# Will this change to a Trainium2 kernel pass its check?

The kernel runs 3 model parts in a row (pythia, gemma, granited) on the 8 cores of one Trainium2 chip. It is written with Tile and Bass and kept as a source tree under src/, which a build step joins into one file. The check builds it, runs it in the instruction-level simulator with the race detector on, and compares the outputs with a reference. The source before the change passes.

## The change

~~~diff
--- a/src/common/arena.py
+++ b/src/common/arena.py
@@ -9,7 +9,9 @@
 G = HA + 20 * KB
 RECV = G + 18 * KB
 RING = RECV + 10 * KB
-RING_END = 191 * KB
+G2 = 173 * KB
+RING_END = G2
+END = G2 + 18 * KB
 class Arena:
     def __init__(self, tc, stack):
         self.sbuf = stack.enter_context(tc.sbuf_pool(name="arena", bufs=1))
--- a/src/common/exchange.py
+++ b/src/common/exchange.py
@@ -1,32 +1,28 @@
-from src.common import arena
-from src.common.env import BF16, GROUPS, P
-def gather(env, out, src, pattern, stream=None, **sizes):
-    with env.tc.collective(replica_groups=GROUPS, shared_outs=[out], sems=1, stream=stream) as cc:
-        (recv,) = cc.sems
-        inc = cc.remote_dma_broadcast_einops(out, src, remote_sem=recv, repeat=pattern, sizes=sizes)
-        cc.wait_inc(recv, inc, acquire=[out])
-def scatter(env, out, src, pattern, stream=None, **sizes):
-    with env.tc.collective(replica_groups=GROUPS, shared_outs=[out], sems=1, stream=stream) as cc:
-        (recv,) = cc.sems
-        inc = cc.remote_dma_broadcast_einops(out, src, remote_sem=recv, rearrange=pattern, sizes=sizes)
-        cc.wait_inc(recv, inc, acquire=[out])
-def to_owners(env, part, stream):
-    recv = env.arena.sb("recv", list(part.shape), BF16, arena.RECV)
-    scatter(env, recv[:], part[:], "R (S p) a c -> S (R p) a c", stream)
-    return recv
+from src.common.env import GROUPS
 class Round:
-    def __init__(self, env, stream, outs):
-        self.env, self.outs, self.turn = env, outs, 0
-        self.opened = env.tc.collective(replica_groups=GROUPS, shared_outs=[o[:] for o in outs], sems=len(outs), stream=stream)
-    def __enter__(self):
+    def __init__(self, env, stream, outs, count):
+        self.turn, self.sent = 0, {}
+        self.opened = env.tc.collective(replica_groups=GROUPS, shared_outs=[o[:] for o in outs], sems=count, stream=stream)
         self.cc = self.opened.__enter__()
-        return self
-    def __exit__(self, *what):
-        return self.opened.__exit__(*what)
-    def gather(self, src, pattern):
-        out, sem = self.outs[self.turn], self.cc.sems[self.turn]
+    def close(self):
+        self.opened.__exit__(None, None, None)
+    def _send(self, out, src, **how):
+        sem = self.cc.sems[self.turn]
+        inc = self.cc.remote_dma_broadcast_einops(out, src, remote_sem=sem, **how)
+        self.sent[self.turn] = (sem, inc, out)
         self.turn += 1
-        inc = self.cc.remote_dma_broadcast_einops(out[:], src, remote_sem=sem, repeat=pattern)
-        self.cc.wait_inc(sem, inc, acquire=[out[:]])
-        return out
+        return self.turn - 1
+    def gather(self, out, src, pattern):
+        return self._send(out, src, repeat=pattern)
+    def scatter(self, out, src, pattern):
+        return self._send(out, src, rearrange=pattern)
+    def arrive(self, turn, block=False):
+        sem, inc, out = self.sent.pop(turn)
+        self.cc.wait_inc(sem, inc, acquire=[out], block_collective=block)
+def gather(env, out, src, pattern, stream):
+    one = Round(env, stream, [out], 1)
+    one.arrive(one.gather(out, src, pattern))
+    one.close()
+def to_owners(ex, recv, part):
+    ex.arrive(ex.scatter(recv[:], part[:], "R (S p) a c -> S (R p) a c"))
 
--- a/src/common/order.py
+++ b/src/common/order.py
@@ -5,11 +5,9 @@
     for gen in gens:
         for _ in gen:
             pass
-def weave(main, *fills, after=None):
+def weave(main, *fills):
     for n, _ in enumerate(main):
         for gen, at, every in fills:
             if n >= at and (n - at) % every == 0:
                 step(gen)
-        if after:
-            after(n)
 
--- a/src/common/owner.py
+++ b/src/common/owner.py
@@ -6,6 +6,7 @@
 BF_AT = [at + 2560 for at in KEEP_AT]
 SQ_AT, T_AT, H_AT, R_AT = (arena.X + 7680 + n for n in (0, 1280, 3840, 5120))
 ROWS_AT = [arena.X + 13312, arena.X + 18432]
+LAST_ROWS_AT = [arena.RECV, arena.RECV + 5120]
 def sum_tokens(env, recv):
     tiles = recv.shape[2] // P
     pieces = []
@@ -13,7 +14,7 @@
         ps = env.state["att"].next("own_sum", [P, n, TOKENS])
         for j in range(n):
             for a in range(2):
-                env.stream.mark = env.nc.tensor.matmul(ps[:, j, 16 * a : 16 * a + 16], lhsT=recv[:, a, P * (lo + j) : P * (lo + j + 1)], rhs=env.consts.token[:], start=True, stop=True)
+                env.nc.tensor.matmul(ps[:, j, 16 * a : 16 * a + 16], lhsT=recv[:, a, P * (lo + j) : P * (lo + j + 1)], rhs=env.consts.token[:], start=True, stop=True)
         pieces.append((ps, lo, n))
     return pieces
 def squares(env, pieces, tiles):
@@ -33,9 +34,9 @@
     return r.unsqueeze(1).to_broadcast([P, n, TOKENS])
 def over_tokens(cols, n):
     return cols.unsqueeze(2).to_broadcast([P, n, TOKENS])
-def rows(env, half, y):
+def rows(env, y, at):
     tiles = y.shape[1]
-    out = env.arena.sb("own_rows", [TOKENS, tiles, P], BF16, ROWS_AT[half])
+    out = env.arena.sb("own_rows", [TOKENS, tiles, P], BF16, at)
     for lo in range(0, tiles, 8):
         n = min(8, tiles - lo)
         ps = env.state["tp"].next("own_rows_t", [TOKENS, n, P], BF16)
@@ -44,8 +45,8 @@
         env.nc.vector.tensor_copy(out=out[:, lo : lo + n, :], in_=ps[:])
         yield
     return out
-def publish(env, half, y, dest):
-    mine = yield from rows(env, half, y)
+def publish(env, half, y, dest, at):
+    mine = yield from rows(env, y, at)
     width = y.shape[1] * P
     every = env.nc.dram_tensor(f"all_{dest.name}{half}", [CORES, TOKENS, width], BF16)
     exchange.gather(env, every[:, :, :], mine[:].rearrange("t k p -> t (k p)"), "R t c -> S R t c", "out")
--- a/src/common/stream.py
+++ b/src/common/stream.py
@@ -1,8 +1,6 @@
 from dataclasses import dataclass
-from concourse import mybir
 from src.common import arena
 from src.common.env import BF16, P
-SYNC = mybir.DependencyInfo(mybir.DependencyClass.Sync, mybir.DependencyReason.DATA)
 @dataclass
 class Load:
     name: str
@@ -11,7 +9,7 @@
     width: int
     pieces: object
     inner: int = 1
-    cut: int = 0
+    run: int = 0
 class Weight:
     def __init__(self, load):
         self.load, self.pages = load, []
@@ -24,14 +22,11 @@
         self.env = env
         self.free = [(arena.RING, arena.RING_END)]
         self.queue, self.held = [], {}
-        self.paced = False
-        self.mark = None
     def add(self, loads):
         for load in loads:
             self.held[load.name] = Weight(load)
             self.queue += [(load, lo) for lo in range(0, load.rows, load.per)]
-        if not self.paced:
-            self.pump()
+        self.pump()
     def give(self, base, end):
         merged = []
         for a, b in sorted(self.free + [(base, end)]):
@@ -40,10 +35,8 @@
             else:
                 merged.append((a, b))
         self.free = merged
-    def tick(self, pages=1):
-        self.pump(pages, self.mark)
-    def pump(self, pages=None, after=None):
-        while self.queue and pages != 0:
+    def pump(self):
+        while self.queue:
             load, lo = self.queue[0]
             hi = min(load.rows, lo + load.per)
             shape = [P, hi - lo, load.width]
@@ -52,17 +45,13 @@
             if at is None:
                 return
             self.queue.pop(0)
-            pages = pages and pages - 1
             self.free = [(a + size if a == at else a, b) for a, b in self.free if (a, b) != (at, at + size)]
             tile = self.env.arena.sb(f"w_{load.name}_{lo}", shape, BF16, at)
             self.held[load.name].pages.append((tile, at, size))
-            step = load.cut or hi - lo
-            for k in range(lo, hi, step):
-                for part, src in load.pieces(tile[:, k - lo : min(hi, k + step) - lo], k, min(hi, k + step)):
-                    dma = self.env.nc.sync.dma_start(out=part, in_=src)
-                    if after:
-                        self.env.tc.add_manual_dep(dma.ins, after.ins.name, SYNC, reason="pace")
-                        after = None
+            for part, src in load.pieces(tile[:], lo, hi):
+                run = load.run or part.shape[-1]
+                for n in range(0, part.shape[-1], run):
+                    self.env.nc.sync.dma_start(out=part[..., n : min(n + run, part.shape[-1])], in_=src[..., n : min(n + run, part.shape[-1])])
     def get(self, name):
         w = self.held[name]
         assert len(w.pages) == -(-w.load.rows // w.load.per), (name, len(w.pages), self.queue[:1], self.free)
@@ -71,8 +60,7 @@
         for name in names:
             for _, at, size in self.held.pop(name).pages:
                 self.give(at, at + size)
-        if not self.paced:
-            self.pump()
+        self.pump()
 def rows_of(src):
     return lambda t, lo, hi: [(t, src[:, lo:hi])]
 
--- a/src/gemma/config.py
+++ b/src/gemma/config.py
@@ -1,9 +1,9 @@
-from src.common.arena import G, HA, NT, X
+from src.common.arena import G2, HA, NT, X
 T, D, HD, FF = 512, 2304, 256, 1152
 KT = D // 128
 EPS = 1e-6
 SCALE, CAP = 0.0625, 50.0
-HT_AT = [G, G + 9216]
+RUN = 256
 QKT_AT = HA
 V_AT = HA + 4096
 MIXT_AT = HA + 6144
@@ -14,7 +14,7 @@
 HID_AT = HA
 GELU_AT = [HA + 18432, HA + 19456]
 ROT_RAW_AT = [X + 20 * 1024, X + 21 * 1024]
-PART_AT = [NT, NT + 10240]
+PART_AT = {"gm_part": [NT, NT + 10240], "gm_down": [G2, G2 + 9216]}
 EIGHT = ("core_a", "core_b", "hbm")
 SHARD = {
     "gemma_w_q": (None, EIGHT),
--- a/src/gemma/mlp.py
+++ b/src/gemma/mlp.py
@@ -4,22 +4,22 @@
 CHUNK = 384
 TILES = CHUNK // P
 def o_loads(env):
-    return [Load("gemma_o", 2, 1, c.D, rows_of(env.ins["gemma_w_o"].rearrange("(k p) n -> p k n", p=P)))]
+    return [Load("gemma_o", 2, 1, c.D, rows_of(env.ins["gemma_w_o"].rearrange("(k p) n -> p k n", p=P)), run=c.RUN)]
 def mlp_loads(env):
     def cols(name, s, k, n):
         src = env.ins[name][:, s * n : (s + 1) * n].rearrange("(k p) n -> p k n", p=P)
-        return Load(f"{name}{s}", k, k // 3, n, rows_of(src))
+        return Load(f"{name}{s}", k, k // 3, n, rows_of(src), run=c.RUN if n > CHUNK else 0)
     pairs = [cols(name, s, c.KT, CHUNK) for s in range(c.FF // CHUNK) for name in ("gemma_w_gate", "gemma_w_up")]
     return pairs + [cols("gemma_w_down", s, c.FF // P, 2 * CHUNK) for s in range(c.D // CHUNK // 2)]
 def rows_out(env, half, name, kt, lhs, rhs, done=lambda s: None):
     nc, st = env.nc, env.state
-    part = st["gm"][f"part{half}"] = env.arena.sb(f"{name}{half}", [P, 2, c.D], BF16, c.PART_AT[half])
+    part = st["gm"][f"part{half}"] = env.arena.sb(f"{name}{half}", [P, 2, c.D], BF16, c.PART_AT[name][half])
     for s in range(c.D // CHUNK):
         for a in range(2):
             toks = slice(P * (2 * half + a), P * (2 * half + a) + P)
             acc = st["acc"].next(name, [P, CHUNK])
             for k in range(kt):
-                env.stream.mark = nc.tensor.matmul(acc[:], lhsT=lhs(k, toks), rhs=rhs(k, s), start=k == 0, stop=k == kt - 1)
+                nc.tensor.matmul(acc[:], lhsT=lhs(k, toks), rhs=rhs(k, s), start=k == 0, stop=k == kt - 1)
             copy = nc.scalar.copy if a else nc.vector.tensor_copy
             copy(out=part[:, a, s * CHUNK : (s + 1) * CHUNK], in_=acc[:])
             if a and half:
@@ -42,7 +42,7 @@
         for j, name in enumerate(names):
             w = env.stream.get(name)
             for k in range(c.KT):
-                env.stream.mark = nc.tensor.matmul(acc[:, j], lhsT=w.at(k, slice(m * P, m * P + P)), rhs=toks[:, k], start=k == 0, stop=k == c.KT - 1)
+                nc.tensor.matmul(acc[:, j], lhsT=w.at(k, slice(m * P, m * P + P)), rhs=toks[:, k], start=k == 0, stop=k == c.KT - 1)
             if j == 0:
                 yield
         g = a.sb("gm_gelu", [P, 256], BF16, c.GELU_AT[m % 2])
--- a/src/gemma/owner.py
+++ b/src/gemma/owner.py
@@ -1,7 +1,14 @@
-from src.common import exchange, owner
+from src.common import arena, exchange, owner
 from src.common.env import ALU, BF16, CORES, F32, P
 from src.gemma import config as c
-def spread(env, half, x, gain):
+def open_round(env, name, width, at, stream):
+    gm = env.state["gm"]
+    recv = env.state["recv"] = env.arena.sb("recv", [P, 2, width], BF16, arena.RECV)
+    gm[name] = [env.arena.sb(f"{name}{half}", [P, CORES, c.KT, owner.TOKENS], BF16, at + 9216 * half) for half in range(2)]
+    env.state["ex"] = exchange.Round(env, stream, [recv, *gm[name]], 4)
+def arrive(env, block=False):
+    env.state["ex"].arrive(env.state["gm"].pop("sent"), block)
+def spread(env, x, gain, into):
     nc, a, gm = env.nc, env.arena, env.state["gm"]
     sq = owner.squares(env, [(x, 0, c.KT)], c.KT)
     yield
@@ -10,14 +17,12 @@
     nc.vector.tensor_tensor(out=t[:], in0=x, in1=owner.over_tiles(r, c.KT), op=ALU.mult)
     h = a.sb("own_h", [P, c.KT, owner.TOKENS], BF16, owner.H_AT)
     nc.vector.tensor_tensor(out=h[:], in0=t[:], in1=owner.over_tokens(gm[gain], c.KT), op=ALU.mult)
-    every = a.sb(f"h_t{half}", [P, CORES, c.KT, owner.TOKENS], BF16, c.HT_AT[half])
-    exchange.gather(env, every[:], h[:], "R f k t -> S f R k t", half)
-    return every
+    gm["sent"] = env.state["ex"].gather(into[:], h[:], "R f k t -> S f R k t")
 def add_normed(env, half, x, gain, out):
     nc, gm = env.nc, env.state["gm"]
-    recv = exchange.to_owners(env, gm[f"part{half}"], half)
+    exchange.to_owners(env.state["ex"], env.state["recv"], gm[f"part{half}"])
     yield
-    pieces = owner.sum_tokens(env, recv)
+    pieces = owner.sum_tokens(env, env.state["recv"])
     sq = owner.squares(env, pieces, c.KT)
     yield
     r = owner.token_rstd(env, sq, c.EPS)
@@ -27,13 +32,12 @@
     nc.vector.tensor_tensor(out=t[:], in0=t[:], in1=owner.over_tokens(gm[gain], c.KT), op=ALU.mult)
     nc.vector.tensor_tensor(out=out, in0=x, in1=t[:], op=ALU.add)
 def enter(env, half):
-    gm = env.state["gm"]
-    gm.setdefault("h", {})[half] = yield from spread(env, half, env.state[f"y0{half}"][:, 0 : c.KT], "g_a")
+    yield from spread(env, env.state[f"y0{half}"][:, 0 : c.KT], "g_a", env.state["gm"]["h"][half])
 def middle(env, half):
     gm = env.state["gm"]
     x2 = gm[f"x2{half}"] = env.arena.sb(f"x2{half}", [P, c.KT, owner.TOKENS], F32, owner.KEEP_AT[half])
     yield from add_normed(env, half, env.state[f"y0{half}"][:, 0 : c.KT], "g_a2", x2[:])
-    gm.setdefault("h2", {})[half] = yield from spread(env, half, x2[:], "g_m")
+    yield from spread(env, x2[:], "g_m", gm["h2"][half])
 def leave(env, half):
     y = env.state[f"y1{half}"] = env.arena.sb(f"y1{half}", [P, c.KT, owner.TOKENS], BF16, owner.BF_AT[half])
     yield from add_normed(env, half, env.state["gm"][f"x2{half}"][:], "g_m2", y[:])
--- a/src/gemma/qkv.py
+++ b/src/gemma/qkv.py
@@ -14,7 +14,7 @@
     acc = env.state["acc"].next("gm_qkv", [P, 2, 256])
     for m in range(2):
         for k in range(c.KT):
-            env.stream.mark = nc.tensor.matmul(acc[:, m], lhsT=w.at(k, slice(m * P, m * P + P)), rhs=toks[:, k], start=k == 0, stop=k == c.KT - 1)
+            nc.tensor.matmul(acc[:, m], lhsT=w.at(k, slice(m * P, m * P + P)), rhs=toks[:, k], start=k == 0, stop=k == c.KT - 1)
         yield acc
     if half == 1:
         env.stream.done(name)
--- a/src/granited/config.py
+++ b/src/granited/config.py
@@ -1,15 +1,16 @@
-from src.common.arena import G, HA, NT
+from src.common.arena import G2, HA, NT, X
 LAYERS, B, D, HEADS, HD, PAST, FF = 3, 32, 2048, 4, 64, 256, 512
 KT = D // 128
 OWN = KT // 8
 EPS = 1e-5
 SCALE = 0.125
 RESIDUAL = 0.5
-CUT = 2048
-ENTRY_AT = NT
-ROUND_AT = [NT + 4096, NT + 11264]
-KT_AT = [G, G + 8192]
-SMALL_AT, SMALL_END = HA + 9216, HA + 20480
+RUN = 256
+ENTRY_AT = NT + 16384
+ROUND_AT = [G2, G2 + 7168]
+KT_AT = [HA + 9216, HA]
+X0_AT = HA + 17408
+SMALL_AT, SMALL_END = X + 13312, X + 23552
 EIGHT = ("core_a", "core_b", "hbm")
 SHARD = {
     "granited_w_q": (None, None, EIGHT),
--- a/src/granited/layers.py
+++ b/src/granited/layers.py
@@ -10,17 +10,18 @@
             fill()
             order.step(keys, turns)
         between(layer)
-        with residual.open_round(env, layer) as ex:
-            key, value = attention.queries(env, layer, feats)
-            mix = attention.run(env, layer, key, value)
-            residual.add(env, mlp.attention_out(env, layer, ex, mix, wait), c.RESIDUAL)
-            feats = residual.share(env, ex, (layer, "g_m"))
-            wait(2)
-            residual.add(env, mlp.run(env, layer, ex, feats, lambda: wait(2)), c.RESIDUAL / 2)
-            if layer < last:
-                feats = residual.share(env, ex, (layer + 1, "g_a"))
-                wait()
-            order.finish(keys)
-            if layer == last:
-                residual.store(env, ex)
+        ex = residual.open_round(env, layer)
+        key, value = attention.queries(env, layer, feats)
+        mix = attention.run(env, layer, key, value)
+        residual.add(env, mlp.attention_out(env, layer, ex, mix, wait), c.RESIDUAL)
+        feats = residual.share(env, ex, (layer, "g_m"))
+        wait(2)
+        residual.add(env, mlp.run(env, layer, ex, feats, lambda: wait(2)), c.RESIDUAL / 2)
+        if layer < last:
+            feats = residual.share(env, ex, (layer + 1, "g_a"))
+            wait()
+        order.finish(keys)
+        if layer == last:
+            residual.store(env, ex)
+        ex.close()
 
--- a/src/granited/mlp.py
+++ b/src/granited/mlp.py
@@ -8,10 +8,10 @@
     tiles = CORES * n
     for m in range(c.OWN):
         for k in range(tiles):
-            env.stream.mark = nc.tensor.matmul(acc[:, m, :], lhsT=w.at(k, slice(m * P, m * P + P)), rhs=every[:, k // n, k % n, :], start=k == 0, stop=k == tiles - 1)
+            nc.tensor.matmul(acc[:, m, :], lhsT=w.at(k, slice(m * P, m * P + P)), rhs=every[:, k // n, k % n, :], start=k == 0, stop=k == tiles - 1)
     return acc
 def attention_out(env, layer, ex, mix, fill):
-    every = ex.gather(mix[:], "R f k t -> S f R k t")
+    every = ex.share(mix, "R f k t -> S f R k t")
     fill()
     acc = own_columns(env, "gr_o", weights.get(env, layer, "w_o"), every)
     weights.done(env, layer, "w_o")
@@ -37,7 +37,7 @@
     nc.vector.tensor_tensor(out=u[:], in0=u[:], in1=g[:], op=ALU.mult)
     hid = tile("hid", [P, n, c.B], BF16)
     nc.vector.scalar_tensor_tensor(out=hid[:], in0=t[:], scalar=1.0, in1=u[:], op0=ALU.add, op1=ALU.mult)
-    every = ex.gather(hid[:], "R f k t -> S f R k t")
+    every = ex.share(hid, "R f k t -> S f R k t")
     fill()
     out = own_columns(env, "gr_down", weights.get(env, layer, "w_down"), every)
     weights.done(env, layer, "w_down")
--- a/src/granited/residual.py
+++ b/src/granited/residual.py
@@ -1,5 +1,5 @@
 from concourse import bass
-from src.common import exchange, norm
+from src.common import arena, exchange, norm
 from src.common.env import ACT, ALU, BF16, CORES, F32, P
 from src.granited import config as c
 class Feats:
@@ -9,18 +9,31 @@
     nc, a, st = env.nc, env.arena, env.state["gr"]
     own = st["small"].tile("entry", [P, c.KT, 16], BF16)
     nc.vector.tensor_copy(out=own[:], in_=env.state["y10"][:, 0 : c.KT, 0:16])
-    every = a.sb("gr_entry", [P, CORES, c.KT, 16], BF16, c.ENTRY_AT)
-    exchange.gather(env, every[:], own[:], "R f k t -> S f R k t", "g0")
+    every, ex = env.state["entry"], env.state["ex"]
+    sent = ex.gather(every[:], own[:], "R f k t -> S f R k t")
     yield
-    raw = st["small"].tile("x0", [P, c.KT, 2, 16], BF16)
+    ex.arrive(sent, block=True)
+    raw = a.sb("gr_x0", [P, c.KT, 2, 16], BF16, c.X0_AT)
     nc.vector.tensor_copy(out=raw[:], in_=every[:, 0:2].rearrange("f r k p -> f k r p"))
-    gained = st["small"].tile("x0g", [P, c.KT, c.B], BF16)
+    gained = a.sb("gr_x0g", [P, c.KT, c.B], BF16, c.X0_AT + 1024)
     flat = raw[:].rearrange("f k r p -> f k (r p)")
     nc.vector.tensor_tensor(out=gained[:], in0=flat, in1=st["cols"][:, 0 : c.KT].unsqueeze(2).to_broadcast([P, c.KT, c.B]), op=ALU.mult)
     from_all = st["x"] = st["small"].tile("x", [P, c.OWN, c.B], F32)
     pid = nc.vector.partition_id()
     nc.vector.tensor_copy(out=from_all[:], in_=flat[:, bass.ds(pid * c.OWN, c.OWN), :])
     st["entry"] = Feats(lambda k: gained[:, k, :], flat)
+class LayerRound(exchange.Round):
+    def __init__(self, env, stream, outs, count):
+        super().__init__(env, stream, outs, count)
+        self.outs = iter(outs)
+    def share(self, src, pattern):
+        out = next(self.outs)
+        self.arrive(self.gather(out[:], src[:], pattern))
+        return out
+def open_entry(env):
+    recv = env.state["recv"] = env.arena.sb("recv", [P, 2, 2304], BF16, arena.RECV)
+    every = env.state["entry"] = env.arena.sb("gr_entry", [P, CORES, c.KT, 16], BF16, c.ENTRY_AT)
+    env.state["ex"] = exchange.Round(env, "c", [recv, every], 3)
 def open_round(env, layer):
     last = layer == c.LAYERS - 1
     shapes = [(2,), (2, c.OWN), (c.FF // P,), (c.OWN,) if last else (2, c.OWN)]
@@ -28,7 +41,7 @@
     for n, shape in enumerate(shapes):
         outs.append(env.arena.sb(f"gr_all{n}", [P, CORES, *shape, c.B], BF16, at))
         at += 2048 if n else 1024
-    return exchange.Round(env, f"g{layer % 2}", outs)
+    return LayerRound(env, f"g{layer % 2}", outs, 4)
 def add(env, acc, scale):
     st = env.state["gr"]
     env.nc.vector.scalar_tensor_tensor(out=st["x"][:], in0=acc[:], scalar=scale, in1=st["x"][:], op0=ALU.mult, op1=ALU.add)
@@ -39,7 +52,7 @@
     for j in range(c.OWN):
         nc.vector.tensor_scalar_mul(out=pay[:, 0, j, :], in0=st["x"][:, j, :], scalar1=st["cols"][:, at + j : at + j + 1])
     nc.scalar.copy(out=pay[:, 1], in_=st["x"][:])
-    every = ex.gather(pay[:], "R f g k t -> S f R g k t")
+    every = ex.share(pay, "R f g k t -> S f R g k t")
     return Feats(lambda k: every[:, k // c.OWN, 0, k % c.OWN, :], every[:, :, 1])
 def squares(env, feats):
     sq = env.state["gr"]["small"].tile("sq", [P, c.KT, c.B], BF16)
@@ -59,7 +72,7 @@
     nc, a, st = env.nc, env.arena, env.state["gr"]
     xb = st["small"].tile("xb", [P, c.OWN, c.B], BF16)
     nc.vector.tensor_copy(out=xb[:], in_=st["x"][:])
-    every = ex.gather(xb[:], "R f k t -> S f R k t")
+    every = ex.share(xb, "R f k t -> S f R k t")
     rows = a.sb("gr_rows", [c.B, c.KT, P], BF16, c.ENTRY_AT)
     for h in range(2):
         ps = env.state["tp"].next("gr_rows_t", [c.B, 8, P], BF16)
--- a/src/granited/weights.py
+++ b/src/granited/weights.py
@@ -7,7 +7,7 @@
     rows = lambda ap: ap.rearrange("(k p) n -> p k n", p=P)
     def one(name, src, per, inner=1):
         _, n, width = src.shape
-        return Load(f"gr{layer}_{name}", n, per, width, rows_of(src), inner=inner, cut=max(1, c.CUT // (2 * width)))
+        return Load(f"gr{layer}_{name}", n, per, width, rows_of(src), inner=inner, run=c.RUN)
     def cache(name):
         return one(name, get(name)[:, 0].rearrange("b (s h) e -> s b (h e)", h=2), 16)
     down = get("w_down").rearrange("(r p m) n -> p r (m n)", p=P, m=4)
--- a/src/pythia/owner.py
+++ b/src/pythia/owner.py
@@ -18,10 +18,11 @@
     x = env.state[f"py_res{half}"] = env.arena.sb(f"xof{half}", [P, c.KT, owner.TOKENS], F32, owner.KEEP_AT[half])
     nc.vector.tensor_tensor(out=x[:], in0=ps[:], in1=owner.over_tokens(env.state["py"]["out_bias"][:], c.KT), op=ALU.add)
 def run(env, half):
+    ex = env.state["ex"]
     x = env.state[f"py_res{half}"]
     y = env.state[f"y0{half}"] = env.arena.sb(f"y0{half}", [P, c.KT, owner.TOKENS], BF16, owner.BF_AT[half])
-    recv = exchange.to_owners(env, env.state[f"py_part{half}"], half)
+    exchange.to_owners(ex, env.state["recv"], env.state[f"py_part{half}"])
     yield
-    for ps, lo, n in owner.sum_tokens(env, recv):
+    for ps, lo, n in owner.sum_tokens(env, env.state["recv"]):
         env.nc.vector.tensor_tensor(out=y[:, lo : lo + n], in0=ps[:], in1=x[:, lo : lo + n], op=ALU.add)
 
--- a/src/schedule.py
+++ b/src/schedule.py
@@ -90,78 +90,72 @@
         for half in range(2):
             yield
             py_owner.residual(env, half)
+    gm_owner.open_round(env, "h", c.D, arena.G, "a")
     weave(py_mlp.out(env, 0), (prepare(), 1, 1))
     own = st["own_chain"] = [chain(py_owner.run(env, half), gm_owner.enter(env, half)) for half in range(2)]
     step(own[0])
-    stream.mark = None
-    def late(n):
-        stream.paced = n >= 8
-    weave(py_mlp.out(env, 1), (own[0], 3, 1), after=late)
+    weave(py_mlp.out(env, 1), (own[0], 3, 1))
 def gemma(env):
     st, stream = env.state, env.stream
     own = st["own_chain"]
     finish(own[0])
+    gm_owner.arrive(env, block=True)
     step(own[1])
-    tick = lambda *at: lambda n: stream.tick() if n in at else None
-    publish = owner.publish(env, 0, st["y00"], env.outs[0])
     gm_qkv.start(env)
-    weave(gm_qkv.run(env, 0), (own[1], 3, 1), after=tick(3, 4))
+    weave(gm_qkv.run(env, 0), (own[1], 3, 1))
     attention = [gm_attention.run(env, half) for half in range(2)]
     gm_qkv.turn_values(env, 0)
     step(attention[0])
     finish(own[1])
-    finish(attention[0])
-    weave(gm_mlp.attention_out(env, 0), (publish, 3, 3))
+    gm_owner.arrive(env)
+    st["ex"].close()
+    gm_owner.open_round(env, "h2", gm_config.D, arena.G2, "b")
+    finish(attention[0], gm_mlp.attention_out(env, 0))
     middle = [gm_owner.middle(env, half) for half in range(2)]
     step(middle[0])
-    weave(gm_qkv.run(env, 1), (middle[0], 3, 1), after=tick(3, 4))
-    finish(publish)
-    publish = owner.publish(env, 1, st["y01"], env.outs[0])
+    weave(gm_qkv.run(env, 1), (middle[0], 3, 1))
+    stream.give(arena.G, arena.RECV)
+    stream.pump()
     gm_qkv.turn_values(env, 1)
     step(attention[1])
     step(middle[0])
     step(attention[1])
-    finish(middle[0], attention[1])
-    weave(gm_mlp.attention_out(env, 1), (publish, 3, 3))
+    finish(middle[0], attention[1], gm_mlp.attention_out(env, 1))
+    gm_owner.arrive(env, block=True)
     step(middle[1])
+    stream.give(arena.NT, gr_config.ENTRY_AT)
+    stream.pump()
     gm_mlp.start(env)
-    weave(gm_mlp.gate_up(env, 0, 0), (middle[1], 3, 1), after=tick(0, 1, 2, 3, 4))
+    weave(gm_mlp.gate_up(env, 0, 0), (middle[1], 3, 1))
     weave(gm_mlp.gate_up(env, 0, 1), (middle[1], 0, 1))
     finish(middle[1])
-    stream.paced = False
-    stream.pump()
+    gm_owner.arrive(env)
+    st["ex"].close()
     gr_tables.fetch(env)
-    for half, s in ((1, 0), (1, 1), (0, 2), (1, 2)):
-        weave(gm_mlp.gate_up(env, half, s), (publish, 2, 2))
-    finish(publish)
+    publish = [owner.publish(env, half, st[f"y0{half}"], env.outs[0], owner.ROWS_AT[half]) for half in range(2)]
+    for n, (half, s) in enumerate(((1, 0), (1, 1), (0, 2), (1, 2))):
+        weave(gm_mlp.gate_up(env, half, s), (publish[n // 2], 2, 2))
+    finish(*publish)
+    gr_residual.open_entry(env)
     gr_tables.build(env)
     finish(gm_mlp.down(env, 0))
     leave = [gm_owner.leave(env, half) for half in range(2)]
     step(leave[0])
     keys = gr_attention.turn_keys(env, 0)
-    def start():
-        yield from leave[0]
-        yield from gr_residual.enter(env)
-    st["gr_start"] = start()
-    weave(gm_mlp.down(env, 1), (st["gr_start"], 4, 2), (keys, 1, 3))
+    start = chain(leave[0], gr_residual.enter(env))
+    weave(gm_mlp.down(env, 1), (start, 4, 2), (keys, 1, 3))
     finish(keys)
-    stream.give(arena.HA, gr_config.SMALL_AT)
-    stream.pump()
+    finish(start)
     step(leave[1])
-    def rest():
-        yield from leave[1]
-        stream.give(arena.RECV, arena.RING)
-        stream.give(*arena.CONSTS["gemma"])
-        stream.pump()
-    st["gm_leave"] = rest()
+    st["gm_leave"] = leave[1]
+    st["ex"].close()
 def granited(env):
-    st = env.state
-    finish(st["gr_start"])
-    out = []
+    st, out = env.state, []
     def between(layer):
         if layer == 1:
             finish(st["gm_leave"])
-            out.extend(owner.publish(env, half, st[f"y1{half}"], env.outs[1]) for half in range(2))
+            env.stream.give(*arena.CONSTS["gemma"])
+            out.extend(owner.publish(env, half, st[f"y1{half}"], env.outs[1], owner.LAST_ROWS_AT[half]) for half in range(2))
             for o in out:
                 step(o, 4)
     gr_layers.run(env, lambda: step(st["gm_leave"]), between)
~~~

## Review

The diff moves RING_END down to G2 = 173 KB and places gm_down parts, round outputs and later granited tiles by absolute offset. This look reads src/common/arena.py from its first line: where do G, RECV, RING and the fixed regions lie, and how does arena.sb place a tile?

~~~text
$ cat -n src/common/arena.py | sed -n '1,60p'
1	from src.common.env import BF16, F32
2	BANK = 2048
3	KB = 1024
4	CONSTS = {"common": (0, 4 * KB), "pythia": (4 * KB, 9 * KB), "gemma": (9 * KB, 14 * KB), "granited": (4 * KB, 9 * KB)}
5	ACT0 = 14 * KB
6	X = ACT0
7	NT = X + 24 * KB
8	HA = NT + 20 * KB
9	G = HA + 20 * KB
10	RECV = G + 18 * KB
11	RING = RECV + 10 * KB
12	RING_END = 191 * KB
13	class Arena:
14	    def __init__(self, tc, stack):
15	        self.sbuf = stack.enter_context(tc.sbuf_pool(name="arena", bufs=1))
16	        self.psum = stack.enter_context(tc.psum_pool(name="banks", bufs=1))
17	        self.top = {layer: start for layer, (start, _) in CONSTS.items()}
18	    def sb(self, name, shape, dtype, at):
19	        return self.sbuf.tile(list(shape), dtype, name=name, tag=f"{name}@{at}", offset=at)
20	    def bank(self, name, bank, shape, dtype=F32):
21	        return self.psum.tile(list(shape), dtype, name=name, tag=f"{name}@{bank}", offset=bank * BANK)
22	    def const(self, layer, name, shape, dtype):
23	        at = self.top[layer]
24	        self.top[layer] = at + bytes_of(shape, dtype)
25	        assert self.top[layer] <= CONSTS[layer][1], (name, self.top[layer])
26	        return self.sb(f"{layer}_{name}", shape, dtype, at)
27	def bytes_of(shape, dtype):
28	    size = 2 if dtype == BF16 else 4
29	    for n in shape[1:]:
30	        size *= n
31	    return (size + 31) // 32 * 32
32	class Banks:
33	    def __init__(self, arena, banks):
34	        self.arena, self.banks, self.turn = arena, banks, 0
35	    def next(self, name, shape, dtype=F32):
36	        bank = self.banks[self.turn % len(self.banks)]
37	        self.turn += 1
38	        return self.arena.bank(name, bank, shape, dtype)
~~~

The lines give X 14 KB, NT 38, HA 58, G 78, RECV 96 and RING 106; with the diff G2 is 173 KB and END 191 KB. Arena.sb places by a fixed offset. The hunk of src/schedule.py orders gives, rounds and chains; this look asks what stands before those lines.

~~~text
$ cat -n src/schedule.py | sed -n '1,80p'
1	from contextlib import ExitStack
2	from itertools import chain
3	from src.common import arena, owner
4	from src.common.arena import Arena, Banks
5	from src.common.consts import Consts, fetch_rows, rows_to_columns, split
6	from src.common.env import Env
7	from src.common.order import finish, step, weave
8	from src.common.stream import Stream
9	from src.gemma import attention as gm_attention
10	from src.gemma import config as gm_config
11	from src.gemma import mlp as gm_mlp
12	from src.gemma import owner as gm_owner
13	from src.gemma import qkv as gm_qkv
14	from src.gemma import tables as gm_tables
15	from src.granited import attention as gr_attention
16	from src.granited import config as gr_config
17	from src.granited import layers as gr_layers
18	from src.granited import residual as gr_residual
19	from src.granited import tables as gr_tables
20	from src.granited import weights as gr_weights
21	from src.pythia import attention as py_attention
22	from src.pythia import config as c
23	from src.pythia import front as py_front
24	from src.pythia import mlp as py_mlp
25	from src.pythia import owner as py_owner
26	from src.pythia import qkv as py_qkv
27	def run(tc, ins, outs):
28	    with ExitStack() as stack:
29	        env = Env(tc, ins, outs)
30	        env.arena = Arena(tc, stack)
31	        env.stream = Stream(env)
32	        env.state.update(acc=Banks(env.arena, [0, 1, 2, 3]), tp=Banks(env.arena, [4, 5]), att=Banks(env.arena, [6, 7]))
33	        with tc.manual_schedule():
34	            pythia(env)
35	            gemma(env)
36	            granited(env)
37	def pythia(env):
38	    st, stream = env.state, env.stream
39	    py_front.load_x(env, 0)
40	    py_front.load_x(env, 1)
41	    py_front.load_x(env, 2)
42	    py_front.load_x(env, 3)
43	    stream.add(py_qkv.loads(env))
44	    env.consts = Consts(env)
45	    rows, tables = py_front.fetch_vectors(env), py_qkv.fetch_tables(env)
46	    py_front.start(env)
47	    first, second = py_front.normalize_dve(env, 0), py_front.normalize_act(env, 1)
48	    step(second)
49	    step(first, 5)
50	    step(second)
51	    finish(first, second)
52	    py_front.vectors(env, rows)
53	    py_qkv.tables(env, *tables)
54	    stream.add(py_mlp.up_loads(env) + py_mlp.out_loads(env) + gm_qkv.loads(env) + gm_mlp.o_loads(env) + gm_mlp.mlp_loads(env))
55	    for layer in range(3):
56	        stream.add(gr_weights.loads(env, layer))
57	    py_qkv.start(env)
58	    turn = [py_front.turn(env, 0), py_front.turn(env, 1)]
59	    step(turn[0], 2)
60	    weave(py_qkv.products(env, 0), (turn[0], 0, 1), (py_front.normalize_act(env, 3), 0, 1), (stats := py_front.normalize_dve(env, 2), 0, 1), (stats, 0, 1))
61	    finish(turn[0], stats)
62	    step(turn[1], 2)
63	    evac = [py_qkv.evacuate(env, 0), py_qkv.evacuate(env, 1)]
64	    weave(py_qkv.products(env, 1), (turn[1], 0, 1), (evac[0], 1, 2))
65	    finish(turn[1], evac[0])
66	    py_front.mlp_branch(env)
67	    env.consts.later(env)
68	    gm_tables.fetch(env)
69	    names = ("b_o", "b_down")
70	    biases = fetch_rows(env, "common", "biases", [env.ins[f"pythia_{name}"] for name in names])
71	    gains = fetch_rows(env, "gemma", "gains", [env.ins[f"gemma_{name}"] for name in gm_tables.GAINS])
72	    step(evac[1])
73	    py_attention.start(env)
74	    st["own"] = Banks(env.arena, [2, 3])
75	    acc, st["acc"] = st["acc"], Banks(env.arena, [0, 1])
76	    attention = py_attention.run(env)
77	    def fill():
78	        finish(evac[1])
79	        yield from attention
80	        py_mlp.gelu(env)
~~~

The arena lines read above place tiles by a plain offset, with no owner check. The diff in src/schedule.py starts the first MLP half after opening round h and weaves gate_up and down; this look reads src/gemma/mlp.py, whose hunks change the part tiles and loads: when does each weight get released, and when is each part written?

~~~text
$ cat -n src/gemma/mlp.py | sed -n '1,75p'
1	from src.common.env import ACT, ALU, BF16, P
2	from src.common.stream import Load, rows_of
3	from src.gemma import config as c
4	CHUNK = 384
5	TILES = CHUNK // P
6	def o_loads(env):
7	    return [Load("gemma_o", 2, 1, c.D, rows_of(env.ins["gemma_w_o"].rearrange("(k p) n -> p k n", p=P)))]
8	def mlp_loads(env):
9	    def cols(name, s, k, n):
10	        src = env.ins[name][:, s * n : (s + 1) * n].rearrange("(k p) n -> p k n", p=P)
11	        return Load(f"{name}{s}", k, k // 3, n, rows_of(src))
12	    pairs = [cols(name, s, c.KT, CHUNK) for s in range(c.FF // CHUNK) for name in ("gemma_w_gate", "gemma_w_up")]
13	    return pairs + [cols("gemma_w_down", s, c.FF // P, 2 * CHUNK) for s in range(c.D // CHUNK // 2)]
14	def rows_out(env, half, name, kt, lhs, rhs, done=lambda s: None):
15	    nc, st = env.nc, env.state
16	    part = st["gm"][f"part{half}"] = env.arena.sb(f"{name}{half}", [P, 2, c.D], BF16, c.PART_AT[half])
17	    for s in range(c.D // CHUNK):
18	        for a in range(2):
19	            toks = slice(P * (2 * half + a), P * (2 * half + a) + P)
20	            acc = st["acc"].next(name, [P, CHUNK])
21	            for k in range(kt):
22	                env.stream.mark = nc.tensor.matmul(acc[:], lhsT=lhs(k, toks), rhs=rhs(k, s), start=k == 0, stop=k == kt - 1)
23	            copy = nc.scalar.copy if a else nc.vector.tensor_copy
24	            copy(out=part[:, a, s * CHUNK : (s + 1) * CHUNK], in_=acc[:])
25	            if a and half:
26	                done(s)
27	            yield
28	def attention_out(env, half):
29	    mixt, w = env.state["gm"]["mixt"], env.stream.get("gemma_o")
30	    yield from rows_out(env, half, "gm_part", 2, lambda k, toks: mixt[:, k, toks], lambda k, s: w.at(k, slice(s * CHUNK, (s + 1) * CHUNK)))
31	    if half:
32	        env.stream.done("gemma_o")
33	def start(env):
34	    env.state["gm"]["hid"] = env.arena.sb("gm_hid", [P, c.FF // P, c.T], BF16, c.HID_AT)
35	def gate_up(env, half, s):
36	    nc, st, a = env.nc, env.state, env.arena
37	    gm = st["gm"]
38	    toks = gm["h2"][half][:].rearrange("f r k (a p) -> f k a r p", a=2)
39	    names = [f"gemma_w_gate{s}", f"gemma_w_up{s}"]
40	    for m in range(TILES):
41	        acc = st["acc"].next("gm_gu", [P, 2, 256])
42	        for j, name in enumerate(names):
43	            w = env.stream.get(name)
44	            for k in range(c.KT):
45	                env.stream.mark = nc.tensor.matmul(acc[:, j], lhsT=w.at(k, slice(m * P, m * P + P)), rhs=toks[:, k], start=k == 0, stop=k == c.KT - 1)
46	            if j == 0:
47	                yield
48	        g = a.sb("gm_gelu", [P, 256], BF16, c.GELU_AT[m % 2])
49	        nc.scalar.activation(out=g[:], in_=acc[:, 0], func=ACT.Gelu_apprx_tanh)
50	        nc.vector.tensor_tensor(out=gm["hid"][:, TILES * s + m, 256 * half : 256 * half + 256], in0=acc[:, 1], in1=g[:], op=ALU.mult)
51	        yield
52	    if half:
53	        env.stream.done(*names)
54	def down(env, half):
55	    hid, get = env.state["gm"]["hid"], env.stream.get
56	    def done(s):
57	        if s % 2:
58	            env.stream.done(f"gemma_w_down{s // 2}")
59	    def rhs(k, s):
60	        return get(f"gemma_w_down{s // 2}").at(k, slice((s % 2) * CHUNK, (s % 2 + 1) * CHUNK))
61	    yield from rows_out(env, half, "gm_down", c.FF // P, lambda k, toks: hid[:, k, toks], rhs, done)
~~~

Line 16 places the parts at c.PART_AT; the diff of src/gemma/config.py keeps the attention parts at NT, and gm_down shares G2 with h2. Hazards now open: one recv tile used twice in a Round, ROUND_AT over gm_down, SMALL over own_rows, entry over gm_part1, the shrunken ring, h at G over pythia tiles. In lib/concourse, where are collective and block_collective, the argument in the diff, defined?

~~~text
$ grep -rnE 'block_collective|def collective|class .*Collective|def wait_inc|shared_outs' lib/concourse
(library or docs, not printed)
~~~

The printed schedule lines 27 to 80 and mlp lines 54 to 61 do not show who else lies at X, NT, HA, G or RECV. This look greps src for arena region names and _AT constants that the diff reuses: which files place tiles in those bytes, and where is SMALL_AT used?

~~~text
$ grep -rnE '^[A-Z_0-9, ]+ = .*(arena|NT|HA|\bG\b|\bX\b|RECV)|arena\.(G|HA|NT|X|RECV|END|RING)|SMALL_|import.*arena' src
src/pythia/config.py:10:QKV_AT = G
src/pythia/config.py:11:QKT_AT = G + 7680
src/pythia/config.py:12:P_AT = [X, X + 1024]
src/pythia/config.py:13:PT_AT = [X + 2048, X + 3072]
src/pythia/config.py:14:MIXN_AT = [X + 4096, X + 4736]
src/pythia/config.py:15:HID_AT = HA
src/pythia/config.py:16:MIXT_AT = HA + 10240
src/pythia/config.py:17:PART_AT = [NT, NT + 10240]
src/pythia/config.py:18:ROT_AT = [X + 5376, X + 6656]
src/pythia/front.py:1:from src.common import arena, norm
src/pythia/front.py:34:    junk = env.arena.sb("ln_junk", [P, c.D], BF16, arena.RECV)
src/schedule.py:3:from src.common import arena, owner
src/schedule.py:148:    stream.give(arena.HA, gr_config.SMALL_AT)
src/schedule.py:153:        stream.give(arena.RECV, arena.RING)
src/gemma/config.py:6:HT_AT = [G, G + 9216]
src/gemma/config.py:7:QKT_AT = HA
src/gemma/config.py:8:V_AT = HA + 4096
src/gemma/config.py:9:MIXT_AT = HA + 6144
src/gemma/config.py:10:S_AT = [HA + 8192, HA + 9728]
src/gemma/config.py:11:P_AT = [HA + 11264, HA + 12032]
src/gemma/config.py:12:PT_AT = [HA + 12800, HA + 13568]
src/gemma/config.py:13:ROPE_AT = [HA + 14336, HA + 16384]
src/gemma/config.py:14:HID_AT = HA
src/gemma/config.py:15:GELU_AT = [HA + 18432, HA + 19456]
src/gemma/config.py:16:ROT_RAW_AT = [X + 20 * 1024, X + 21 * 1024]
src/gemma/config.py:17:PART_AT = [NT, NT + 10240]
src/common/owner.py:1:from src.common import arena, exchange, norm
src/common/owner.py:5:KEEP_AT = [arena.X, arena.X + 3840]
src/common/owner.py:7:SQ_AT, T_AT, H_AT, R_AT = (arena.X + 7680 + n for n in (0, 1280, 3840, 5120))
src/common/owner.py:8:ROWS_AT = [arena.X + 13312, arena.X + 18432]
src/common/arena.py:7:NT = X + 24 * KB
src/common/arena.py:8:HA = NT + 20 * KB
src/common/arena.py:9:G = HA + 20 * KB
src/common/arena.py:10:RECV = G + 18 * KB
src/common/arena.py:11:RING = RECV + 10 * KB
src/common/stream.py:3:from src.common import arena
src/common/stream.py:25:        self.free = [(arena.RING, arena.RING_END)]
src/common/env.py:8:AXX = mybir.AxisListType.X
src/common/exchange.py:1:from src.common import arena
src/common/exchange.py:14:    recv = env.arena.sb("recv", list(part.shape), BF16, arena.RECV)
(47 lines in all)
~~~

The greps name tile.py near lines 603 to 802 for the collective context, and src/pythia/config.py 10 to 18, where QKV_AT is at G and PART_AT at NT. The print stops before all 47 lines, and no user of SMALL_END is among those printed. One Round now sends twice into recv: what does tile.py 603 to 682 say that bears on the two sends?

~~~text
$ cat -n lib/concourse/tile.py | sed -n '603,682p'
(library or docs, not printed)
~~~

For block_collective in src/common/exchange.py of the diff, the grep pointed to wait_inc at tile.py 727 to 802. This look asks what a wait without block orders against later sends.

~~~text
$ cat -n lib/concourse/tile.py | sed -n '727,806p'
(library or docs, not printed)
~~~

The grep over src printed one use of SMALL_AT, the give at src/schedule.py line 148; what fetch does was not shown yet. The diff moves SMALL_AT onto X+13312, where ROWS_AT[0] also lies, and runs gr_tables.fetch before the publish generators. This look reads src/granited/tables.py: does fetch or build create tiles in the small region?

~~~text
$ cat -n src/granited/tables.py | sed -n '1,60p'
1	from concourse import bass
2	from src.common.consts import rows_to_columns
3	from src.common.env import ALU, BF16, F32, P
4	from src.granited import config as c
5	class Small:
6	    def __init__(self, env):
7	        self.env, self.places, self.at = env, {}, c.SMALL_AT
8	    def tile(self, name, shape, dtype):
9	        if name not in self.places:
10	            self.places[name] = self.at
11	            size = 4 if dtype == F32 else 2
12	            for n in shape[1:]:
13	                size *= n
14	            self.at += (size + 31) // 32 * 32
15	            assert self.at <= c.SMALL_END, name
16	        return self.env.arena.sb(f"gr_{name}", shape, dtype, self.places[name])
17	def fetch(env):
18	    nc, a, i = env.nc, env.arena, env.ins
19	    st = env.state["gr"] = {"small": Small(env)}
20	    const = lambda name, shape, dtype=BF16: a.const("granited", name, shape, dtype)
21	    rows = const("gain_rows", [c.KT + 5 * c.OWN, P])
22	    nc.gpsimd.dma_start(out=rows[0 : c.KT, :], in_=i["granited_g_a"][0].rearrange("(k p) -> k p", p=P))
23	    at = c.KT
24	    st["gains"] = {}
25	    for layer in range(c.LAYERS):
26	        for name in ("g_a", "g_m"):
27	            if (layer, name) != (0, "g_a"):
28	                mine = i[f"granited_{name}"][layer].rearrange("(r k p) -> r k p", k=c.OWN, p=P)[bass.ds(env.pid, 1)]
29	                nc.gpsimd.dma_start(out=rows[at : at + c.OWN, :], in_=mine.rearrange("o k p -> (o k) p"))
30	                st["gains"][layer, name] = at
31	                at += c.OWN
32	    st["gain_rows"] = rows
33	    raw = const("rot_raw", [P, 2])
34	    for j, name in enumerate(("granited_cos", "granited_sin")):
35	        for s in range(4):
36	            nc.gpsimd.dma_start(out=raw[32 * s : 32 * s + 32, j : j + 1], in_=i[name].rearrange("o c -> c o"))
37	    st["rot_raw"] = raw
38	    sel = st["sel"] = const("sel", [P, 4, 2, 2, 32])
39	    nc.gpsimd.memset(sel[:], 0.0)
40	    for d in range(2):
41	        copy = sel[:, d].rearrange("p h s e -> p h (s e)")
42	        nc.gpsimd.affine_select(out=copy, in_=copy, compare_op=ALU.not_equal, fill=1.0, base=-64 * d, pattern=[[0, 2], [-1, 64]], channel_multiplier=1)
43	        for s in range(2):
44	            turn = sel[:, 2 + d, :, s, :]
45	            nc.gpsimd.affine_select(out=turn, in_=turn, compare_op=ALU.not_equal, fill=2.0 * s - 1.0, base=-64 * d - 32 * (1 - s), pattern=[[0, 2], [-1, 32]], channel_multiplier=1)
46	    join = st["join"] = const("join", [P, 2, 2, 64])
47	    nc.gpsimd.memset(join[:], 0.0)
48	    for d in range(2):
49	        for h in range(2):
50	            nc.gpsimd.affine_select(out=join[:, d, d], in_=join[:, d, d], compare_op=ALU.not_equal, fill=1.0, base=-64 * h, pattern=[[-1, 64]], channel_multiplier=1)
51	    st["ident"] = const("ident", [P, P], F32)
52	    st["bd"] = const("blocks", [P, c.B, 2, c.HEADS])
53	    nc.gpsimd.memset(st["bd"][:], 0.0)
54	def build(env):
55	    nc, st = env.nc, env.state["gr"]
56	    st["cols"] = rows_to_columns(env, "granited", "gain", st["gain_rows"])
57	    st["rot"] = env.arena.const("granited", "rot", [P, 2], F32)
58	    nc.vector.tensor_copy(out=st["rot"][:], in_=st["rot_raw"][:])
59	    nc.vector.tensor_copy(out=st["ident"][:], in_=env.consts.ident[:])
~~~

The tile.py lines show that a wait with block_collective=True is executed by Pool and holds the later sends of its own collective; tables.py fetch makes no small tile. open_round stores h in state gm before prepare runs, and the ring is 67 KB (173 minus 106). Which lines create state gm, build each Load and call get or done?

~~~text
$ grep -rnE 'Load\(|one\(|"gm"\] =|setdefault|stream\.(get|done|add)|def (get|done|fits|find)|weights\.(get|done)|^(LAYERS|T|D|KT|CUT|H|FF|LEN|TOK)[ ,].*=|\.update\(' src
src/pythia/config.py:2:T, D, HEADS, HD, FF = 512, 2560, 4, 80, 1280
src/pythia/config.py:6:KT = D // 128
src/pythia/mlp.py:8:    return [Load(f"py_up{s}", c.KT, 10, UP_COLS, rows_of(src[:, :, s * UP_COLS : (s + 1) * UP_COLS])) for s in range(c.FF // UP_COLS)]
src/pythia/mlp.py:15:        w = env.stream.get(f"py_up{slab}")
src/pythia/mlp.py:23:            env.stream.done(f"py_up{slab}")
src/pythia/mlp.py:36:    down = [Load(f"py_down{s}", c.FF // P, 5, n, rows_of(src[:, :, s * n : (s + 1) * n])) for s in range(c.D // n)]
src/pythia/mlp.py:37:    o = Load("py_o", 3, 1, c.D, lambda t, lo, hi: [(t[0 : min(P, 320 - P * lo), 0], w_o[P * lo : min(320, P * hi), :])])
src/pythia/mlp.py:43:    w_o = env.stream.get("py_o")
src/pythia/mlp.py:45:        w_d = env.stream.get(f"py_down{s}")
src/pythia/mlp.py:56:                env.stream.done(f"py_down{s}", *(["py_o"] if s == c.D // n - 1 else []))
src/pythia/front.py:15:    env.state.setdefault("py_x", {})[i] = t
src/pythia/qkv.py:20:    env.state["py"].update(bias=bias, rot=rot)
src/pythia/qkv.py:24:    return [Load("py_qkv", c.KT, SLAB, c.QKV, lambda t, lo, hi: [(t[:, :, j * n : (j + 1) * n], src[:, lo:hi]) for j, src in enumerate(srcs)])]
src/pythia/qkv.py:42:    weight = env.stream.get("py_qkv")
src/pythia/qkv.py:54:        env.stream.done("py_qkv")
src/schedule.py:32:        env.state.update(acc=Banks(env.arena, [0, 1, 2, 3]), tp=Banks(env.arena, [4, 5]), att=Banks(env.arena, [6, 7]))
src/schedule.py:43:    stream.add(py_qkv.loads(env))
src/schedule.py:54:    stream.add(py_mlp.up_loads(env) + py_mlp.out_loads(env) + gm_qkv.loads(env) + gm_mlp.o_loads(env) + gm_mlp.mlp_loads(env))
src/schedule.py:56:        stream.add(gr_weights.loads(env, layer))
src/gemma/owner.py:31:    gm.setdefault("h", {})[half] = yield from spread(env, half, env.state[f"y0{half}"][:, 0 : c.KT], "g_a")
src/gemma/owner.py:36:    gm.setdefault("h2", {})[half] = yield from spread(env, half, x2[:], "g_m")
src/gemma/config.py:2:T, D, HD, FF = 512, 2304, 256, 1152
src/gemma/config.py:3:KT = D // 128
src/gemma/tables.py:7:    st = env.state["gm"] = {"rot_raw": []}
src/gemma/mlp.py:7:    return [Load("gemma_o", 2, 1, c.D, rows_of(env.ins["gemma_w_o"].rearrange("(k p) n -> p k n", p=P)))]
src/gemma/mlp.py:11:        return Load(f"{name}{s}", k, k // 3, n, rows_of(src))
src/gemma/mlp.py:26:                done(s)
src/gemma/mlp.py:29:    mixt, w = env.state["gm"]["mixt"], env.stream.get("gemma_o")
src/gemma/mlp.py:32:        env.stream.done("gemma_o")
src/gemma/mlp.py:43:            w = env.stream.get(name)
src/gemma/mlp.py:53:        env.stream.done(*names)
src/gemma/mlp.py:55:    hid, get = env.state["gm"]["hid"], env.stream.get
src/gemma/mlp.py:56:    def done(s):
src/gemma/mlp.py:58:            env.stream.done(f"gemma_w_down{s // 2}")
src/gemma/qkv.py:5:    one = lambda name: Load(name, c.KT, 9, c.HD, rows_of(env.ins[name].rearrange("(k p) n -> p k n", p=P)))
src/gemma/qkv.py:6:    return [one("gemma_w_q"), one("gemma_w_k"), one("gemma_w_v")]
src/gemma/qkv.py:13:    nc, w = env.nc, env.stream.get(name)
src/gemma/qkv.py:20:        env.stream.done(name)
src/common/stream.py:66:    def get(self, name):
src/common/stream.py:70:    def done(self, *names):
(64 lines in all)
~~~

State gm is created in src/gemma/tables.py line 7, called through gm_tables.fetch at schedule line 68, likely ahead of open_round. Load sizes are partly shown. Pythia places QKV at G and MIXT at HA+10240. Does schedule 80 to 159 finish attention before round h is opened at G?

~~~text
$ cat -n src/schedule.py | sed -n '80,159p'
80	        py_mlp.gelu(env)
81	    weave(py_mlp.up(env), (fills := fill(), 0, 1))
82	    finish(fills)
83	    st["acc"] = acc
84	    for half in range(2):
85	        py_owner.fetch_x(env, half)
86	    def prepare():
87	        py_owner.bias(env, split(rows_to_columns(env, "common", "biases", biases), names, c.KT))
88	        yield
89	        yield from gm_tables.build(env, split(rows_to_columns(env, "gemma", "gains", gains), gm_tables.GAINS, gm_config.KT))
90	        for half in range(2):
91	            yield
92	            py_owner.residual(env, half)
93	    weave(py_mlp.out(env, 0), (prepare(), 1, 1))
94	    own = st["own_chain"] = [chain(py_owner.run(env, half), gm_owner.enter(env, half)) for half in range(2)]
95	    step(own[0])
96	    stream.mark = None
97	    def late(n):
98	        stream.paced = n >= 8
99	    weave(py_mlp.out(env, 1), (own[0], 3, 1), after=late)
100	def gemma(env):
101	    st, stream = env.state, env.stream
102	    own = st["own_chain"]
103	    finish(own[0])
104	    step(own[1])
105	    tick = lambda *at: lambda n: stream.tick() if n in at else None
106	    publish = owner.publish(env, 0, st["y00"], env.outs[0])
107	    gm_qkv.start(env)
108	    weave(gm_qkv.run(env, 0), (own[1], 3, 1), after=tick(3, 4))
109	    attention = [gm_attention.run(env, half) for half in range(2)]
110	    gm_qkv.turn_values(env, 0)
111	    step(attention[0])
112	    finish(own[1])
113	    finish(attention[0])
114	    weave(gm_mlp.attention_out(env, 0), (publish, 3, 3))
115	    middle = [gm_owner.middle(env, half) for half in range(2)]
116	    step(middle[0])
117	    weave(gm_qkv.run(env, 1), (middle[0], 3, 1), after=tick(3, 4))
118	    finish(publish)
119	    publish = owner.publish(env, 1, st["y01"], env.outs[0])
120	    gm_qkv.turn_values(env, 1)
121	    step(attention[1])
122	    step(middle[0])
123	    step(attention[1])
124	    finish(middle[0], attention[1])
125	    weave(gm_mlp.attention_out(env, 1), (publish, 3, 3))
126	    step(middle[1])
127	    gm_mlp.start(env)
128	    weave(gm_mlp.gate_up(env, 0, 0), (middle[1], 3, 1), after=tick(0, 1, 2, 3, 4))
129	    weave(gm_mlp.gate_up(env, 0, 1), (middle[1], 0, 1))
130	    finish(middle[1])
131	    stream.paced = False
132	    stream.pump()
133	    gr_tables.fetch(env)
134	    for half, s in ((1, 0), (1, 1), (0, 2), (1, 2)):
135	        weave(gm_mlp.gate_up(env, half, s), (publish, 2, 2))
136	    finish(publish)
137	    gr_tables.build(env)
138	    finish(gm_mlp.down(env, 0))
139	    leave = [gm_owner.leave(env, half) for half in range(2)]
140	    step(leave[0])
141	    keys = gr_attention.turn_keys(env, 0)
142	    def start():
143	        yield from leave[0]
144	        yield from gr_residual.enter(env)
145	    st["gr_start"] = start()
146	    weave(gm_mlp.down(env, 1), (st["gr_start"], 4, 2), (keys, 1, 3))
147	    finish(keys)
148	    stream.give(arena.HA, gr_config.SMALL_AT)
149	    stream.pump()
150	    step(leave[1])
151	    def rest():
152	        yield from leave[1]
153	        stream.give(arena.RECV, arena.RING)
154	        stream.give(*arena.CONSTS["gemma"])
155	        stream.pump()
156	    st["gm_leave"] = rest()
157	def granited(env):
158	    st = env.state
159	    finish(st["gr_start"])
~~~

Lines 81 to 82 finish the fills before the new open_round line, so attention at G is traced by then, and gemma weights fit: q, k, v, o and the first pair are 14 pages of 4608 bytes, against 68608 in the ring. What sizes and queue order do the layer weights have in src/granited/weights.py, whose hunk adds run?

~~~text
$ cat -n src/granited/weights.py | sed -n '1,50p'
1	from src.common.env import P
2	from src.common.stream import Load, rows_of
3	from src.granited import config as c
4	def loads(env, layer):
5	    i = env.ins
6	    get = lambda name: i[f"granited_{name}"][layer]
7	    rows = lambda ap: ap.rearrange("(k p) n -> p k n", p=P)
8	    def one(name, src, per, inner=1):
9	        _, n, width = src.shape
10	        return Load(f"gr{layer}_{name}", n, per, width, rows_of(src), inner=inner, cut=max(1, c.CUT // (2 * width)))
11	    def cache(name):
12	        return one(name, get(name)[:, 0].rearrange("b (s h) e -> s b (h e)", h=2), 16)
13	    down = get("w_down").rearrange("(r p m) n -> p r (m n)", p=P, m=4)
14	    weight = lambda name, per: one(name, rows(get(name)), per)
15	    return [
16	        cache("k_past"), weight("w_q", 8), weight("w_k", 16), weight("w_v", 16), cache("v_past"), weight("w_o", 8),
17	        weight("w_gate", 4), weight("w_up", 4), one("w_down", down, 2, inner=4),
18	    ]
19	def get(env, layer, name):
20	    return env.stream.get(f"gr{layer}_{name}")
21	def done(env, layer, *names):
22	    env.stream.done(*(f"gr{layer}_{name}" for name in names))
~~~

Granited pages are 4 KB or 2 KB, one layer is 84 KB, and the two gives in gemma leave 101 KB (67+18+16), so the queue fits. Still open: round h now takes G and RECV before prepare, which runs py_owner.residual on the rows of fetch_x at schedule line 85. Where do src/pythia/owner.py's tiles lie?

~~~text
$ cat -n src/pythia/owner.py | sed -n '1,28p'
1	from concourse import bass
2	from src.common import exchange, owner
3	from src.common.env import ALU, BF16, CORES, F32, P
4	from src.pythia import config as c
5	def bias(env, cols):
6	    out = env.state["py"]["out_bias"] = env.arena.const("pythia", "out_bias", [P, c.KT], F32)
7	    env.nc.vector.tensor_tensor(out=out[:], in0=cols["b_o"], in1=cols["b_down"], op=ALU.add)
8	def fetch_x(env, half):
9	    xo = env.state[f"py_xo{half}"] = env.arena.sb(f"xo{half}", [owner.TOKENS, c.D], BF16, owner.ROWS_AT[half])
10	    src = env.ins["pythia_x"].rearrange("(i a r p) c -> i a r p c", i=2, a=2, r=CORES)
11	    for a in range(2):
12	        env.nc.gpsimd.dma_start(out=xo[16 * a : 16 * a + 16, :], in_=src[half, a, bass.ds(env.pid, 1)].rearrange("o p c -> (o p) c"))
13	def residual(env, half):
14	    nc, xo = env.nc, env.state[f"py_xo{half}"]
15	    ps = env.state["tp"].next("xo_t", [P, c.KT, owner.TOKENS], BF16)
16	    for k in range(c.KT):
17	        nc.tensor.transpose(ps[:, k, :], xo[:, P * k : P * k + P], env.consts.ident[: owner.TOKENS, : owner.TOKENS])
18	    x = env.state[f"py_res{half}"] = env.arena.sb(f"xof{half}", [P, c.KT, owner.TOKENS], F32, owner.KEEP_AT[half])
19	    nc.vector.tensor_tensor(out=x[:], in0=ps[:], in1=owner.over_tokens(env.state["py"]["out_bias"][:], c.KT), op=ALU.add)
20	def run(env, half):
21	    x = env.state[f"py_res{half}"]
22	    y = env.state[f"y0{half}"] = env.arena.sb(f"y0{half}", [P, c.KT, owner.TOKENS], BF16, owner.BF_AT[half])
23	    recv = exchange.to_owners(env, env.state[f"py_part{half}"], half)
24	    yield
25	    for ps, lo, n in owner.sum_tokens(env, recv):
26	        env.nc.vector.tensor_tensor(out=y[:, lo : lo + n], in0=ps[:], in1=x[:, lo : lo + n], op=ALU.add)
~~~

The tiles xo, xof and y0 of this file lie at ROWS_AT, KEEP_AT and BF_AT, all in X, so opening h at G and recv at RECV before prepare hits none of them. Among what was not opened: sum_tokens piece sizes, the ready-signal code itself and granited attention. What does the check say of the changed kernel?

## Verdict

1. The change keeps one collective Round open per phase, reuses recv for two scatters in it, shrinks the ring to 106..173 KB, and moves h2, gm_down and round outputs to G2.
2. Reuse of recv weighs most. Before, each scatter had its own collective with recv in shared_outs. Now the gather of h, h2 or entry is computed from recv's sums, and arrive(block=True) is a Pool wait that holds this Round's later sends (tile.py 746-750) until the peers' gathers have landed; the second scatter follows. The gather of h takes 18 of pythia's 20 tiles.
3. The blocking waits count gathers that need only the first scatter, so no cycle appears.
4. At G2, gm_down0 and gm_down1 (9216 bytes each) replace h2 halves after their gate_up reads. Round g0 takes 7168 bytes over gm_down0, already scattered; gm_down1 starts at 9216.
5. Keys at HA+9216 clear gm_hid (9*512*2 = 9216); x0 starts at HA+17408. Small tiles at X+13312 follow finish(*publish); fetch makes none. Late rows use RECV after gm_leave. Entry at 54 KB lies above the given 38..54 KB.
6. Ring: gemma's q, k, v, o and first pair are 14 pages of 4608 = 64512 of 68608 bytes; granited has 84 KB per layer against 101 KB. Fragmentation was not fully simulated, and the ready-signal code and granited attention remain unread: open, judged small.
7. State gm exists before open_round. The kernel likely passes.

Forecast: passes.

## The check

~~~text
tile_stack_pythia_gemma_granited.py: 29 modules, 1395 lines
Relative error of output 0 in the simulator: 4.063e-03
Relative error of output 1 in the simulator: 6.368e-03
Relative error of output 2 in the simulator: 7.577e-03
1 passed
~~~

## What the pass rests on

The check passed, with relative errors 4.063e-03, 6.368e-03 and 7.577e-03 on the three outputs. The two scatters of round h both write recv, and the blocking arrive after finish(own[0]) is what stands between them. Does the kernel still pass when that arrive announces the gather without block, so that Pool no longer executes its wait?

The executing wait on the gather of h0 keeps a core from sending its second pythia part into the peers' recv before every peer has sent its gather, which is computed from the sums of recv. Without the block, the second scatter reads py_part1 alone, so nothing orders a peer's write into recv against this core's matmuls of sum_tokens on the first scatter.

~~~diff
--- a/src/schedule.py
+++ b/src/schedule.py
@@ -99,7 +99,7 @@
     st, stream = env.state, env.stream
     own = st["own_chain"]
     finish(own[0])
-    gm_owner.arrive(env, block=True)
+    gm_owner.arrive(env)
     step(own[1])
     gm_qkv.start(env)
     weave(gm_qkv.run(env, 0), (own[1], 3, 1))
~~~

Data race: the race detector likely raises RaceCondition on recv, with a peer's remote DMA write of the second scatter against a matmul read of the first one in sum_tokens.

~~~text
tile_stack_pythia_gemma_granited.py: 29 modules, 1395 lines
E   concourse.bass_interp.WorkerRaceCondition: Worker process crashed during simulation: 1 (exit code 1), 2 (exit code 1), 3 (exit code 1), 4 (exit code 1), 5 (exit code 1), 6 (exit code 1), 7 (exit code 1), 8 (exit code 1)
E   Worker 1 raised bass_rust.RaceCondition: Multi-core race on recv_1223: prior op issued by core 0, current op issued by core 5 (detected on core 0)
E   WRITE(recv_1223) without proper synchronization with prior op READ(recv_1223) which is core 0 PE instruction #1659, but this WRITE is only synchronized with core 0 PE instructions through #1554.
E   Prior Instruction I-7336 :  PE Ldweights wait:S[DMAHOSTGEN1_88]>=16 in=[dt.bfloat16@recv_1223_set:[[5120, 128], [1, 128]]] tile_size=(128, 128) tile_position=(0, 0)  layer=timed_kernel
E   Current Instruction I-1737 :  PL RemoteDMABroadcastHostgenTriggerAnt wait:S[Activation_88]>=55 out=[dt.bfloat16@recv_1223_set:[[5120, 128], [1, 5120]]] in=[dt.bfloat16@part1_1458_set:[[5120, 128], [1, 5120]]] contiguous_bytes=10240 remote_sem=103 remote_sem_name=collective_2_88 local_sem_update=SyncUpdate(sync_type='semaphore', id=132, ant_name='DMAHOSTGEN3_88', update_mode='sem-add-imm', update_value=16, update_reg=None) src_stride_d=4194304 src_stride_i=262144 src_stride_j=0 dst_stride_s=4194304 dst_stride_i=262144 dst_stride_j=0 dim_i=16 dim_j=1 dst_shared=False cce=0 cce_dtype=0 replica_group_size=8 port_peer_only=False  layer=timed_kernel
E   Prior READ AP: PhysicalAccessPattern(ap=[[5120, 128], [1, 128]], offset=0, dtype=dt.bfloat16, dynamic_ap_info=None, memref='recv_1223', memsetref='recv_1223_set', shape_register=None, bass_ap=None)
E   Current WRITE AP: PhysicalAccessPattern(ap=[[5120, 16], [1, 5120]], offset=409600, dtype=dt.bfloat16, dynamic_ap_info=None, memref='recv_1223', memsetref='recv_1223_set', shape_register=None, bass_ap=None)
E   Shadow view of prior READ:1230
E   Shadow view of current WRITE:1214
E   Prior Instruction Traceback:
E     File "test_sim_stack_pythia_gemma_granited.py", line 1161, in test_tile_stack_pythia_gemma_granited
E       _rtest()
E     File "test_sim_stack_pythia_gemma_granited.py", line 867, in test_tile_stack_pythia_gemma_granited
E       _ret = tile_stack_pythia_gemma_granited_kernel(tc, ins, outs)
E     File "src/main.py:8, in tile_stack_pythia_gemma_granited_kernel
E       schedule__run(tc, ins, outs)
E     File "src/schedule.py:34, in schedule__run
E       schedule__pythia(env)
E     File "src/schedule.py:97, in schedule__pythia
E       common_order__weave(pythia_mlp__out(env, 1), (own[0], 3, 1))
E     File "src/common/order.py:12, in common_order__weave
E       common_order__step(gen)
E     File "src/common/order.py:3, in common_order__step
E       next(gen, None)
E     File "src/pythia/owner.py:26, in pythia_owner__run
E       for ps, lo, n in common_owner__sum_tokens(env, env.state["recv"]):
E     File "src/common/owner.py:17, in common_owner__sum_tokens
E       env.nc.tensor.matmul(ps[:, j, 16 * a : 16 * a + 16], lhsT=recv[:, a, common_env__P * (lo + j) : common_env__P * (lo + j + 1)], rhs=env.consts.token[:], start=True, stop=True)
E   Current Instruction Traceback:
E     File "test_sim_stack_pythia_gemma_granited.py", line 1161, in test_tile_stack_pythia_gemma_granited
E       _rtest()
E     File "test_sim_stack_pythia_gemma_granited.py", line 867, in test_tile_stack_pythia_gemma_granited
E       _ret = tile_stack_pythia_gemma_granited_kernel(tc, ins, outs)
E     File "src/main.py:8, in tile_stack_pythia_gemma_granited_kernel
E       schedule__run(tc, ins, outs)
E     File "src/schedule.py:35, in schedule__run
E       schedule__gemma(env)
E     File "src/schedule.py:103, in schedule__gemma
E       common_order__step(own[1])
E     File "src/common/order.py:3, in common_order__step
...
E       trigger = self.tc.nc.gpsimd.remote_dma_broadcast_einops(
E     File "concourse/bass.py", line 830, in remote_dma_broadcast_einops
E   (The other workers' errors are in this exception's `raised`, and on stderr.)
1 failed
~~~

## Why

Round h, opened in src/schedule.py, scatters py_part0 and later py_part1 into one recv tile. Between them each core gathers h0, computed from its sums over recv, and gm_owner.arrive(env, block=True) makes Pool wait for the peers' gathers before it issues the second scatter. With block removed at that one place, the run raised RaceCondition: core 5's write of part1 into recv against a PE read in sum_tokens on core 0. That isolates this wait; no run isolates the blocking waits of the h2 and entry rounds, the smaller ring or the G2 placements. In these runs reuse of recv held with an executed wait between the two scatters or, before the change, with a collective for each scatter, and failed in one open Round without an executed wait between them.

Read before the verdict: src/common/arena.py:1-60, src/schedule.py:1-80, src/gemma/mlp.py:1-75, lib/concourse/tile.py:603-682, lib/concourse/tile.py:727-806, src/granited/tables.py:1-60, src/schedule.py:80-159, src/granited/weights.py:1-50, src/pythia/owner.py:1-28.
